# Will this change to a Trainium2 kernel pass its check?

The kernel runs 3 model parts in a row (gptneo, yuan, nllbd) on the 8 cores of one Trainium2 chip. It is written with Tile and Bass and kept as a source tree under src/, which a build step joins into one file. The check builds it, runs it in the instruction-level simulator with the race detector on, and compares the outputs with a reference. The source before the change passes.

## The change

~~~diff
--- a/src/schedule.py
+++ b/src/schedule.py
@@ -16,9 +16,9 @@
     keys_values = yuan_load.keys(k) + yuan_load.values(k)
     w_qk = [(*pair, None) for c in range(2) for pair in yuan_load.projection(k, c)]
     stream.feed(k, 0, load.up(k) + load.down(k))
-    stream.feed(k, yuan.KEY_LOADS[0], keys_values[:12], ahead=4)
+    stream.feed(k, yuan.KEY_LOADS, keys_values[:16], ahead=4)
     stream.feed(k, yuan.W_LOADS, w_qk, ahead=4)
-    stream.feed(k, yuan.KEY_LOADS[12], keys_values[12:])
+    stream.feed(k, yuan.VALUE_LOADS, keys_values[16:])
     stream.feed(k, nllbd.ATT_LOADS, [load for i in range(3) for load in nllbd_load.projection(k, i)])
     consts.make(k)
     k.act.wait_ge(k.sem["boot"], consts.BOOT)
@@ -34,10 +34,10 @@
     stream.batch(k, "w_v", yuan_load.projection(k, 2), k.act)
     vectors.emit(k)
     nllbd_vectors.emit(k)
-    for n in range(yuan.EARLY[0]):
+    for n in range(yuan.EARLY):
         keys.emit(k, n)
     finish.emit(k)
-    for n in range(yuan.EARLY[0], yuan.EARLY[1]):
+    for n in range(yuan.EARLY, 32):
         keys.emit(k, n)
 def yuan_layer(k):
     project.emit(k)
@@ -46,11 +46,7 @@
     consts.causal(k, nllbd.NEG)
     stream.batch(k, "w_o", yuan_load.w_o(k), k.pool)
     exchange.gather(k, k.at["y0_all"][:, :, :], k.at["y0"][:, :], "got_y0")
-    first = yuan.EARLY[1]
-    for n in range(32):
-        if first + n < 32:
-            keys.emit(k, first + n)
-        scores.emit(k, n)
+    scores.emit(k)
     soft.emit(k)
     values.emit(k)
     output.emit(k)
--- a/src/yuan/config.py
+++ b/src/yuan/config.py
@@ -2,9 +2,9 @@
 WIDTH, HEADS, DEPTH, PAST = 2048, 2, 128, 128
 COLS = WIDTH // 8
 EPS, SCALE = 1e-06, 0.088388348
-EARLY = 14, 24
-KEY_LOADS = (*range(END_LOADS, END_LOADS + 12), *range(END_LOADS + 16, END_LOADS + 20))
-W_LOADS = END_LOADS + 12
+EARLY = 14
+KEY_LOADS = END_LOADS
+W_LOADS = END_LOADS + 16
 VALUE_LOADS = END_LOADS + 20
 LAST_LOADS = END_LOADS + 36
 EIGHT = ("core_a", "core_b", "hbm")
--- a/src/yuan/keys.py
+++ b/src/yuan/keys.py
@@ -1,8 +1,8 @@
-from src.common import evac, pe
+from src.common import evac, exchange, pe
 from src.common.names import LOAD, RING
 from src.yuan import config
 def emit(k, n):
-    at, sem, i, bank = k.at, k.sem, config.KEY_LOADS[n // 2], k.bf16("keys", n % 4)
+    at, sem, i, bank = k.at, k.sem, config.KEY_LOADS + n // 2, k.bf16("keys", n % 4)
     k.pe.wait_ge(sem[f"ring{i % RING}"], LOAD * (i // RING + 1))
     if n >= 4:
         k.pe.wait_ge(sem["kt_dve" if n % 2 else "kt_act"], n // 2 - 1)
@@ -11,6 +11,8 @@
     out = at["kt"][:, n, :].rearrange("p (c r s) -> p c r s", c=8, r=8)
     tile = bank.rearrange("p (r c s) -> p c r s", c=8, r=8)
     engine, done = ((k.act, sem["kt_act"]), (k.dve, sem["kt_dve"]))[n % 2]
+    if n in (27, 28):
+        engine.wait_ge(sem["sent"], exchange.SENT)
     engine.wait_ge(sem["kt_pe"], n + 1)
     evac.copy(k, engine, out, tile).then_inc(done, 1)
 
--- a/src/yuan/scores.py
+++ b/src/yuan/scores.py
@@ -1,18 +1,18 @@
 from src.yuan import rotate
-def emit(k, n):
+def emit(k):
     at, sem = k.at, k.sem
-    if n == 0:
-        k.pe.wait_ge(sem["rot_dve"], rotate.SPREAD)
-        k.pe.wait_ge(sem["qkv_act"], 1)
-    k.pe.wait_ge(sem["kt_dve" if n % 2 else "kt_act"], n // 2 + 1)
+    k.pe.wait_ge(sem["rot_dve"], rotate.SPREAD)
+    k.pe.wait_ge(sem["qkv_act"], 1)
+    k.pe.wait_ge(sem["kt_act"], 16)
+    k.pe.wait_ge(sem["kt_dve"], 16)
     for h in range(2):
-        for f in range(4):
-            c = 2 * f + h
-            mm = k.pe.matmul(
-                k.psum["scores"][h][32 * f : 32 * f + 32, 0:128],
-                at["spread"][:, 4 * h + f, n * 32 : n * 32 + 32], at["kt"][:, n, c * 128 : c * 128 + 128],
-                start=n == 0, stop=n == 31, tile_position=(0, 32 * f),
-            )
-        if n == 31:
-            mm.then_inc(sem["sc_pe"], 1)
+        for n in range(32):
+            for f in range(4):
+                c = 2 * f + h
+                mm = k.pe.matmul(
+                    k.psum["scores"][h][32 * f : 32 * f + 32, 0:128],
+                    at["spread"][:, 4 * h + f, n * 32 : n * 32 + 32], at["kt"][:, n, c * 128 : c * 128 + 128],
+                    start=n == 0, stop=n == 31, tile_position=(0, 32 * f),
+                )
+        mm.then_inc(sem["sc_pe"], 1)
 
~~~

## Review

The diff emits the last 8 of the 32 key transposes ahead of yuan_layer too, reorders the stream loads, and adds a wait on sem sent with exchange.SENT for n 27 and 28. This read of src/schedule.py, the first file of the diff, is to find out in what order the stages are emitted and what stands ahead of the moved keys.

~~~text
$ cat -n src/schedule.py | sed -n '1,75p'
1	from src.common import bias, consts, exchange, pe, stream
2	from src.common.names import ACT, BF16, DVE
3	from src.gptneo import down, finish, load, norm, up
4	from src.nllbd import attend, memory, merge, mlp, plan, project as nllbd_project
5	from src.nllbd import config as nllbd
6	from src.nllbd import finish as nllbd_finish
7	from src.nllbd import load as nllbd_load
8	from src.nllbd import norm as nllbd_norm
9	from src.nllbd import vectors as nllbd_vectors
10	from src.yuan import keys, output, project, rotate, scores, soft, values, vectors
11	from src.yuan import config as yuan
12	from src.yuan import load as yuan_load
13	def gptneo_layer(k):
14	    stream.batch(k, "rows", load.rows(k), k.act)
15	    stream.batch(k, "small", load.small(k), k.act)
16	    keys_values = yuan_load.keys(k) + yuan_load.values(k)
17	    w_qk = [(*pair, None) for c in range(2) for pair in yuan_load.projection(k, c)]
18	    stream.feed(k, 0, load.up(k) + load.down(k))
19	    stream.feed(k, yuan.KEY_LOADS[0], keys_values[:12], ahead=4)
20	    stream.feed(k, yuan.W_LOADS, w_qk, ahead=4)
21	    stream.feed(k, yuan.KEY_LOADS[12], keys_values[12:])
22	    stream.feed(k, nllbd.ATT_LOADS, [load for i in range(3) for load in nllbd_load.projection(k, i)])
23	    consts.make(k)
24	    k.act.wait_ge(k.sem["boot"], consts.BOOT)
25	    consts.table(k, ACT.Gelu_apprx_tanh)
26	    norm.emit(k)
27	    stream.batch(k, "cos", yuan_load.small(k), k.pool)
28	    stream.batch(k, "small3", nllbd_load.small(k), k.pool)
29	    load.own_columns(k)
30	    consts.later(k)
31	    up.emit(k)
32	    consts.table(k, ACT.Exp)
33	    down.emit(k)
34	    stream.batch(k, "w_v", yuan_load.projection(k, 2), k.act)
35	    vectors.emit(k)
36	    nllbd_vectors.emit(k)
37	    for n in range(yuan.EARLY[0]):
38	        keys.emit(k, n)
39	    finish.emit(k)
40	    for n in range(yuan.EARLY[0], yuan.EARLY[1]):
41	        keys.emit(k, n)
42	def yuan_layer(k):
43	    project.emit(k)
44	    rotate.emit(k)
45	    bias.make(k)
46	    consts.causal(k, nllbd.NEG)
47	    stream.batch(k, "w_o", yuan_load.w_o(k), k.pool)
48	    exchange.gather(k, k.at["y0_all"][:, :, :], k.at["y0"][:, :], "got_y0")
49	    first = yuan.EARLY[1]
50	    for n in range(32):
51	        if first + n < 32:
52	            keys.emit(k, first + n)
53	        scores.emit(k, n)
54	    soft.emit(k)
55	    values.emit(k)
56	    output.emit(k)
57	def attention(k):
58	    at, sem = k.at, k.sem
59	    stream.feed(k, nllbd.ATT_LOADS + 3, nllbd_load.attention(k))
60	    nllbd_load.own_columns(k)
61	    k.pe.wait_ge(sem["causal"], 2)
62	    nllbd_norm.emit(k, 0, at["y1_all"], "got_y1")
63	    nllbd_project.own(k)
64	    k.pe.wait_ge(sem["proj_act"], 2)
65	    k.pe.wait_ge(sem["proj_dve"], 1)
66	    attend.emit(
67	        k, 0, at["qkt"][:, 0:128], at["qkt"][:, 128:256], [at["v3"]], nllbd_vectors.own(k, "b_v"),
68	        at["mixt3"][:, :], at["mixes3"][:, :, :], "got_mix3",
69	    )
70	    memory.turn(k)
71	    pe.warm(k, 2)
72	    merge.emit(k, 0, at["mixes3"], "got_mix3")
73	    memory.keys(k)
74	    pe.warm(k, 2)
75	    k.pe.wait_ge(sem["got_x2"], exchange.ALL)
~~~

schedule.py lines 40 and 41 put keys 14 to 23 after finish.emit and before project.emit, and lines 50 to 52 put keys 24 to 31 after project.emit, so keys ahead of project now grow from 24 to 32. The diff guards n 27 and 28 with exchange.SENT, so memory is likely shared there. Who places kt, who increments sent, and who reads the KEY_LOADS, W_LOADS and VALUE_LOADS counts?

~~~text
$ grep -rnE '"kt"|"sent"|SENT\b|KEY_LOADS|W_LOADS|VALUE_LOADS|EARLY|END_LOADS|kt_(act|dve|pe)' src
src/gptneo/config.py:8:END_LOADS = 17
src/schedule.py:19:    stream.feed(k, yuan.KEY_LOADS[0], keys_values[:12], ahead=4)
src/schedule.py:20:    stream.feed(k, yuan.W_LOADS, w_qk, ahead=4)
src/schedule.py:21:    stream.feed(k, yuan.KEY_LOADS[12], keys_values[12:])
src/schedule.py:37:    for n in range(yuan.EARLY[0]):
src/schedule.py:40:    for n in range(yuan.EARLY[0], yuan.EARLY[1]):
src/schedule.py:49:    first = yuan.EARLY[1]
src/schedule.py:88:    k.pool.wait_ge(sem["sent"], 8 * exchange.SENT)
src/schedule.py:103:    k.pool.wait_ge(sem["sent"], 11 * exchange.SENT)
src/schedule.py:110:        k.pool.wait_ge(k.sem["sent"], 5 * exchange.SENT)
src/common/arena.py:18:    (B, 65536, (("kt", [128, 32, 1024], BF16),)),
src/common/semaphores.py:7:    "sent",
src/common/exchange.py:2:SENT = 16
src/common/exchange.py:4:    k.pool.remote_dma_broadcast_einops(out, src, k.sem[sem], k.sem["sent"], repeat="R p c -> S p R c")
src/common/exchange.py:6:    k.pool.remote_dma_broadcast_einops(out, src, k.sem[sem], k.sem["sent"], repeat="R (j t) c -> S (R j) t c", sizes={"t": 8})
src/common/exchange.py:8:    k.pool.remote_dma_broadcast_einops(out, src, k.sem[sem], k.sem["sent"], rearrange="R p S c -> S p R c")
src/yuan/config.py:1:from src.gptneo.config import END_LOADS
src/yuan/config.py:5:EARLY = 14, 24
src/yuan/config.py:6:KEY_LOADS = (*range(END_LOADS, END_LOADS + 12), *range(END_LOADS + 16, END_LOADS + 20))
src/yuan/config.py:7:W_LOADS = END_LOADS + 12
src/yuan/config.py:8:VALUE_LOADS = END_LOADS + 20
src/yuan/config.py:9:LAST_LOADS = END_LOADS + 36
src/yuan/values.py:9:        i = config.VALUE_LOADS + g // 2
src/yuan/project.py:20:            i = config.W_LOADS + 2 * c + t // 8
src/yuan/plan.py:3:    "kt_pe", "kt_act", "kt_dve",
src/yuan/scores.py:7:    k.pe.wait_ge(sem["kt_dve" if n % 2 else "kt_act"], n // 2 + 1)
src/yuan/scores.py:13:                at["spread"][:, 4 * h + f, n * 32 : n * 32 + 32], at["kt"][:, n, c * 128 : c * 128 + 128],
src/yuan/load.py:11:    return [(k.at["kv"][:, n : n + 2, :], past[:, n : n + 2, :], ("kt_pe", n + 2)) for n in range(0, 32, 2)]
src/yuan/keys.py:5:    at, sem, i, bank = k.at, k.sem, config.KEY_LOADS[n // 2], k.bf16("keys", n % 4)
src/yuan/keys.py:8:        k.pe.wait_ge(sem["kt_dve" if n % 2 else "kt_act"], n // 2 - 1)
src/yuan/keys.py:10:    pe.transposes(k, bank, tiles).then_inc(sem["kt_pe"], 1)
src/yuan/keys.py:11:    out = at["kt"][:, n, :].rearrange("p (c r s) -> p c r s", c=8, r=8)
src/yuan/keys.py:13:    engine, done = ((k.act, sem["kt_act"]), (k.dve, sem["kt_dve"]))[n % 2]
src/yuan/keys.py:14:    engine.wait_ge(sem["kt_pe"], n + 1)
~~~

The grep shows kt placed at src/common/arena.py line 18 and sent incremented from src/common/exchange.py lines 4, 6 and 8, while schedule.py lines 88, 103 and 110 wait on it. This read of arena.py, followed from line 18, asks which tiles overlap kt and at which offsets.

~~~text
$ cat -n src/common/arena.py | sed -n '1,75p'
1	from math import prod
2	from src.common.names import BF16, F32
3	BASE, END = 16512, 229344
4	A = BASE
5	B = A + 65536
6	D = B + 65536
7	E = D + 24576
8	LANES = (
9	    (A, 65536, (("w_up", [128, 16, 1024], BF16), ("w_down", [128, 8, 2048], BF16))),
10	    (B, 2048, (("gb3", [6, 1024], BF16),)),
11	    (B + 32768, 1024, (("gb_rows", [32, 128], BF16), ("x_own", [128, 256], BF16))),
12	    (B + 40960, 24576, (
13	        ("x", [128, 2048], BF16), ("h", [128, 2048], BF16), ("ht", [128, 16, 128], BF16), ("hidt", [128, 8, 128], BF16),
14	        ("part", [128, 8, 256], BF16), ("parts", [128, 8, 256], BF16), ("b_up", [1, 1024], BF16),
15	    )),
16	    (B + 40960, 512, (("y0sq", [128, 256], BF16),)),
17	    (A, 65536, (("kv", [128, 32, 1024], BF16),)),
18	    (B, 65536, (("kt", [128, 32, 1024], BF16),)),
19	    (D, 24576, (("w_qkv", [128, 3, 8, 512], BF16),)),
20	    (E, 8192, tuple((f"turn{i}", [128, 256], F32) for i in (1, 2, 3, 4))),
21	    (E, 8192, (
22	        ("p0", [128, 128], F32), ("p1", [128, 128], F32), ("pn", [128, 256], BF16), ("pt", [128, 256], BF16),
23	        ("pd", [128, 8, 256], BF16),
24	    )),
25	    (E, 8192, (("y1_all", [128, 16, 70], F32),)),
26	    (E + 8192, 16384, (("spread", [128, 8, 1024], BF16),)),
27	    (D, 24576, (("pick", [8, 8, 128], BF16), ("causal", [128, 128], BF16))),
28	    (E + 8192, 16384, (
29	        ("mixes3", [128, 8, 128], BF16), ("mixesc", [128, 8, 128], BF16), ("parts3", [128, 8, 128], BF16),
30	        ("all_x2", [128, 8, 70], F32), ("all_x3", [128, 8, 70], F32), ("y2_all", [128, 8, 128], BF16),
31	    )),
32	    (B, 65536, (
33	        ("w_att", [128, 4, 8, 128], BF16), ("w_o3", [128, 8, 128], BF16), ("w_co3", [128, 8, 128], BF16),
34	        ("w_up3", [128, 8, 512], BF16), ("w_down3", [128, 4, 1024], BF16),
35	    )),
36	    (A, 65536, (
37	        ("mem", [128, 3, 1024], BF16), ("memt", [128, 8, 384], BF16), ("w_ck", [128, 8, 128], BF16),
38	        ("w_cv", [128, 8, 128], BF16), ("h3", [128, 1024], BF16), ("ht3", [128, 8, 128], BF16), ("mv3", [128, 2], F32),
39	        ("rstd3", [128, 1], F32), ("qkt", [128, 256], BF16), ("qct", [128, 128], BF16), ("v3", [128, 128], BF16),
40	        ("p3", [128, 2, 384], BF16), ("inv3", [128, 2, 128], BF16), ("pt3", [128, 2, 384], BF16),
41	        ("shift3", [128, 2], F32), ("tot3", [128, 2], F32), ("mixt3", [128, 128], BF16), ("mixtc", [128, 128], BF16),
42	        ("own_x2", [128, 128], F32), ("msg_x2", [128, 70], F32), ("msg_x3", [128, 70], F32),
43	        ("own_x3", [128, 128], F32), ("x_own3", [128, 64], F32), ("hidt3", [128, 512], BF16),
44	        ("part3", [128, 8, 128], BF16), ("y2", [128, 128], BF16),
45	    )),
46	    (E + 24576, END - E - 24576, (
47	        ("ident", [128, 128], BF16), ("perm", [128, 128], BF16), ("unperm", [128, 128], BF16), ("ones", [1, 128], BF16),
48	        ("mhalf", [128, 1], F32), ("spare", [128, 1], F32), ("own8", [128, 8], F32),
49	        ("gb", [128, 32], F32), ("b_down", [1, 256], BF16), ("g_next", [1, 256], BF16), ("g_next32", [128, 2], F32),
50	        ("stats", [128, 4, 6], F32), ("mv", [128, 2], F32), ("rstd", [128, 1], F32), ("y0", [128, 256], BF16),
51	        ("msg0", [128, 129], F32), ("msgs0", [128, 8, 129], F32), ("y0_all", [128, 8, 256], BF16),
52	        ("w_o", [128, 16, 256], BF16), ("turns", [1, 192], BF16), ("cos", [128, 128], F32), ("sin", [128, 64], F32),
53	        ("ms", [128, 1], F32), ("rs", [128, 1], F32), ("rsq", [128, 1], F32), ("q16", [128, 256], BF16),
54	        ("v16", [128, 256], BF16), ("s_new", [128, 2], F32), ("p_new", [128, 2], F32), ("shift", [128, 2], F32),
55	        ("sum", [128, 2], F32), ("tot", [128, 2], F32), ("diag0", [128, 128], BF16), ("diag1", [128, 128], BF16),
56	        ("mixt", [128, 256], BF16), ("mixes", [128, 8, 256], BF16), ("y1", [128, 2, 70], F32),
57	        ("gb3f", [128, 6, 8], F32), ("own3t", [128, 6], F32), ("up3t", [128, 4], F32), ("kct", [128, 384], BF16),
58	        ("vc", [128, 384], BF16), ("own3", [6, 128], BF16), ("cols3", [3, 128], BF16), ("up3", [4, 128], BF16),
59	    )),
60	)
61	def spots():
62	    out = {}
63	    for base, room, tensors in LANES:
64	        at = base
65	        for name, shape, dtype in tensors:
66	            out[name] = (at, shape, dtype)
67	            at += -(-prod(shape[1:]) * (4 if dtype == F32 else 2) // 32) * 32
68	        assert at <= base + room, (tensors[0][0], at - base, room)
69	    return out
70	def place(nc, name, offset, shape, dtype):
71	    return nc.alloc_sbuf_tensor_at(name, shape, dtype, offset=offset)
~~~

The kt slice n lies at B plus 2048 times n, so by lines 12 to 18 n 24 and 25 cover ht, 26 hidt, 27 and 28 part, 29 and 30 parts, 31 b_up, and 20 also y0sq. Old keys from 24 on came after project. Who reads and writes these tiles, on which engine?

~~~text
$ grep -rnE 'at\["(part|parts|ht|hidt|b_up|x|h|y0sq)"\]|at\[name|exchange\.(scatter|gather|[a-z_]+)\(|got_parts|got_part' src
src/gptneo/down.py:12:                k.psum["down1"][n][:, :], at["hidt"][:, j, :], at["w_down"][:, j, n * 512 : n * 512 + 512],
src/gptneo/down.py:19:        out = at["part"][:, 2 * n : 2 * n + 2, :].rearrange("p a c -> p (a c)")
src/gptneo/down.py:24:    exchange.scatter(k, at["parts"][:, :, :], at["part"][:, :, :], "got_parts")
src/gptneo/norm.py:7:    pieces = [at["x"][:, 512 * c : 512 * c + 512] for c in range(4)]
src/gptneo/norm.py:10:    norms.centre(k, at["h"], pieces, at["mv"], at["rstd"][:, 0:1], sem["n1_dve"], 7)
src/gptneo/norm.py:20:            k.bf16("turn1", t // 4)[:, t % 4 * 128 : t % 4 * 128 + 128], at["h"][:, t * 128 : t * 128 + 128], at["ident"][:, :]
src/gptneo/norm.py:29:            evac.affine(k, engine, at["ht"][:, t, :], tile, gain, bias).then_inc(done, 1)
src/gptneo/plan.py:7:    "got_parts", "got_y0t", "got_y0",
src/gptneo/up.py:16:                at["w_up"][:, t, j * 128 : j * 128 + 128], at["ht"][:, t, :],
src/gptneo/up.py:23:            at["b_up"][:, j * 128 : j * 128 + 128], at["ones"][:, :],
src/gptneo/up.py:31:            at["hidt"][:, 4 * half : 4 * half + 4, :], k.psum["hid1"][half][:, :].rearrange("p (j n) -> p j n", j=4),
src/gptneo/finish.py:9:    k.pe.wait_ge(sem["got_parts"], exchange.ALL)
src/gptneo/finish.py:11:        mm = k.pe.matmul(acc, at["perm"][:, :], at["parts"][:, r, :], start=False, stop=r == 7)
src/gptneo/finish.py:17:        at["y0sq"][:, :], at["y0"][:, :], ACT.Square, accum_out=at["msg0"][:, 128:129]
src/gptneo/finish.py:34:    exchange.gather(k, at["msgs0"][:, :, :], at["msg0"][:, :], "got_y0t")
src/gptneo/load.py:6:    out = [(k.at["x"][:, :], k.ins["gptneo_x"][:, :], None)]
src/gptneo/load.py:19:        (k.at["b_up"][:, :], k.ins["gptneo_b_up"][:].unsqueeze(0)),
src/nllbd/mlp.py:40:    exchange.scatter(k, at["parts3"][:, :, :], at["part3"][:, :, :], "got_parts3")
src/nllbd/merge.py:27:    exchange.gather(k, at[f"all_x{u + 2}"][:, :, :], msg[:, :], f"got_x{u + 2}")
src/nllbd/plan.py:10:    "got_mix3", "got_x2", "got_mixc", "got_x3", "got_parts3", "got_y2",
src/nllbd/finish.py:8:    k.pe.wait_ge(sem["got_parts3"], exchange.ALL)
src/nllbd/finish.py:14:    exchange.gather(k, at["y2_all"][:, :, :], at["y2"][:, :], "got_y2")
src/nllbd/attend.py:44:    exchange.gather_rows(k, mixes, mixt, arrived)
src/nllbd/load.py:20:    return [(k.at[name + "3"][:, :, :], tiles(k, name), gate)]
src/schedule.py:48:    exchange.gather(k, k.at["y0_all"][:, :, :], k.at["y0"][:, :], "got_y0")
src/schedule.py:113:            k.sp.clobber_nop([k.sp.lower_ap(k.at[name + "_all"][:, :, :])])
src/common/kit.py:17:        return self.at[name][:, :, :].rearrange("p a c -> p (a c)")
src/yuan/soft.py:7:    col = lambda name, h: at[name][:, h : h + 1]
src/yuan/output.py:6:    exchange.gather(k, at["mixes"][:, :, :], at["mixt"][:, :], "got_mix")
src/yuan/output.py:25:    flat = [at[name][:, :, :].rearrange("p n c -> p (n c)") for name in ("y1_all", "y1")]
src/yuan/output.py:26:    exchange.gather(k, flat[0].rearrange("p (r c) -> p r c", r=8), flat[1], "got_y1")
src/yuan/rotate.py:17:    split = lambda name: at[name][:, :].rearrange("p (h t e) -> p h t e", h=2, t=2)
~~~

part is sent by the scatter at down.py line 24 and parts is read by PE at finish.py line 11. finish.py line 34 sends msg0 by a gather, which exchange.py line 4 also counts on sent. This read of finish.py asks what stands on Pool before that second send and which steps follow the read of parts.

~~~text
$ cat -n src/gptneo/finish.py | sed -n '1,60p'
1	from src.common import exchange
2	from src.common.names import ACT, BF16, OP
3	def emit(k):
4	    at, sem = k.at, k.sem
5	    acc = k.psum["y0"][0][:, 0:256]
6	    k.pe.wait_ge(sem["x_own"], 16)
7	    k.pe.matmul(acc, at["perm"][:, :], at["x_own"][:, :], start=True, stop=False)
8	    k.pe.matmul(acc, at["ones"][:, :], at["b_down"][:, :], start=False, stop=False)
9	    k.pe.wait_ge(sem["got_parts"], exchange.ALL)
10	    for r in range(8):
11	        mm = k.pe.matmul(acc, at["perm"][:, :], at["parts"][:, r, :], start=False, stop=r == 7)
12	    mm.then_inc(sem["sum_pe"], 1)
13	    k.dve.wait_ge(sem["sum_pe"], 1)
14	    k.dve.tensor_copy(at["y0"][:, :], acc).then_inc(sem["sum_dve"], 1)
15	    k.act.wait_ge(sem["sum_dve"], 1)
16	    k.act.activation(
17	        at["y0sq"][:, :], at["y0"][:, :], ACT.Square, accum_out=at["msg0"][:, 128:129]
18	    ).then_inc(sem["sum_act"], 1)
19	    k.pe.wait_ge(sem["sum_dve"], 1)
20	    k.pe.wait_ge(sem["vec_dve"], 3)
21	    for i in range(2):
22	        k.pe.transpose(
23	            k.bf16("y0t")[:, i * 128 : i * 128 + 128], at["y0"][:, i::2], at["ident"][:, :]
24	        ).then_inc(sem["sum_pe"], 1)
25	    k.dve.wait_ge(sem["vec_dve"], 3)
26	    k.dve.wait_ge(sem["sum_pe"], 3)
27	    for i in range(2):
28	        k.dve.tensor_scalar(
29	            at["msg0"][:, i * 64 : i * 64 + 64].bitcast(BF16), k.bf16("y0t")[:, i * 128 : i * 128 + 128],
30	            at["g_next32"][:, i : i + 1], None, op0=OP.mult,
31	        ).then_inc(sem["sum_dve"], 1)
32	    k.pool.wait_ge(sem["sum_act"], 1)
33	    k.pool.wait_ge(sem["sum_dve"], 3)
34	    exchange.gather(k, at["msgs0"][:, :, :], at["msg0"][:, :], "got_y0t")
~~~

The lines of the grep name part, parts and the scatter at down.py lines 19 and 24 but not the waits between them. This read of down.py asks which engines evict into part, which PE reads of hidt come first and what Pool waits for before the scatter.

~~~text
$ cat -n src/gptneo/down.py | sed -n '1,30p'
1	from src.common import evac, exchange
2	from src.common.names import LOAD, RING
3	from src.gptneo import config
4	def emit(k):
5	    at, sem = k.at, k.sem
6	    for j in range(8):
7	        i = config.DOWN_LOADS + j
8	        k.pe.wait_ge(sem[f"ring{i % RING}"], LOAD * (i // RING + 1))
9	        k.pe.wait_ge(sem["up_act"], 1 + j // 4)
10	        for n in range(4):
11	            mm = k.pe.matmul(
12	                k.psum["down1"][n][:, :], at["hidt"][:, j, :], at["w_down"][:, j, n * 512 : n * 512 + 512],
13	                start=j == 0, stop=j == 7,
14	            )
15	            if j == 7:
16	                mm.then_inc(sem["down_pe"], 1)
17	    for n in range(4):
18	        engine, done = ((k.act, sem["down_act"]), (k.dve, sem["down_dve"]))[n % 2]
19	        out = at["part"][:, 2 * n : 2 * n + 2, :].rearrange("p a c -> p (a c)")
20	        engine.wait_ge(sem["down_pe"], n + 1)
21	        evac.copy(k, engine, out, k.psum["down1"][n][:, :]).then_inc(done, 1)
22	    k.pool.wait_ge(sem["down_act"], 2)
23	    k.pool.wait_ge(sem["down_dve"], 2)
24	    exchange.scatter(k, at["parts"][:, :, :], at["part"][:, :, :], "got_parts")
~~~

Pool's scatter waits for the evictions of part, and the msg0 gather waits for sum_act 1 and sum_dve 3 alone at finish.py lines 32 to 33, with no wait on sent between. This read of exchange.py, followed from the grep's lines 2 to 8, asks how each send counts on sent and whether it waits for the previous send.

~~~text
$ cat -n src/common/exchange.py | sed -n '1,30p'
1	ALL = 16
2	SENT = 16
3	def gather(k, out, src, sem):
4	    k.pool.remote_dma_broadcast_einops(out, src, k.sem[sem], k.sem["sent"], repeat="R p c -> S p R c")
5	def gather_rows(k, out, src, sem):
6	    k.pool.remote_dma_broadcast_einops(out, src, k.sem[sem], k.sem["sent"], repeat="R (j t) c -> S (R j) t c", sizes={"t": 8})
7	def scatter(k, out, src, sem):
8	    k.pool.remote_dma_broadcast_einops(out, src, k.sem[sem], k.sem["sent"], rearrange="R p S c -> S p R c")
~~~

Both sends count on sent, and exchange.py lines 1 to 8 hold no wait between them. What do the docs say of the order of two remote broadcasts: does each count on the local semaphore in steps per queue, and do they finish in issue order?

~~~text
$ grep -rnE 'remote_dma_broadcast|local_sem|lsem' docs
(library or docs, not printed)
~~~

docs/trainium-docs/engines/05-dma-engines.md line 181 names the local semaphore of a remote send but does not give the steps; the question of order stays open. Where in lib/concourse is the broadcast defined, and which lines speak of its local count and order of completion?

~~~text
$ grep -rnE 'def remote_dma_broadcast|local_sem.{0,60}(increment|by|\+|16|2|order)|(increment|order).{0,80}local_sem' lib/concourse
(library or docs, not printed)
~~~

The grep pointed to lib/concourse/bass.py line 811 and lib/concourse/bass_core_rust.pyi line 284 as definitions of the broadcast, without its counting. This read of bass.py around line 811 asks how many counts one broadcast adds to the local semaphore, and whether two broadcasts may interleave them.

~~~text
$ cat -n lib/concourse/bass.py | sed -n '805,860p'
(library or docs, not printed)
~~~

bass.py lines 811 to 846 wrap the two access patterns and hand the arguments on, so the count and order of sends are not shown there; the grep also pointed to bass_core_rust.pyi line 284. This read asks whether its text gives the count per send and the order of completion of two sends.

~~~text
$ cat -n lib/concourse/bass_core_rust.pyi | sed -n '284,345p'
(library or docs, not printed)
~~~

The grep also pointed to docs/trainium-docs/engines/05-dma-engines.md line 181. This read asks which rule surrounds that line for a wait on a count lower than the total of issued sends.

~~~text
$ cat -n docs/trainium-docs/engines/05-dma-engines.md | sed -n '150,200p'
(library or docs, not printed)
~~~

05-dma-engines.md line 152 says, of DMAs counted by then_inc in steps of 16, that with two of them in flight on one semaphore a wait meant for the first can pass before its data has landed, since early counts of the second help to reach it; the pyi stub gave no text on order. For sent, the threshold 16 stands while two sends may be in flight. Open: stream.feed and the PSUM banks, which were not read. Does the check report the race on sent?

## Verdict

1. The change emits keys 24 to 31 before project, moves the weight loads behind the key loads, and batches the scores.
2. kt slice n lies at B + 2048n (arena.py line 18). By lines 12 to 14, from B + 40960, slices 24 and 25 cover ht, 26 hidt, 27 and 28 part, 29 and 30 parts, 31 b_up.
3. ht, hidt and b_up are closed for PE reads by program order: keys.py makes ACT and DVE wait on kt_pe, which PE raises after its up and down work. parts is closed: finish.py lines 11 to 15 order PE's reads before DVE and, through sum_dve, ACT.
4. part is read by the core's own scatter (down.py line 24). The wait on got_parts (finish.py line 9) is no wait on sent. Before, keys 27 and 28 followed project; now the added wait for sent at 16 is the guard.
5. That guard weighs most. The msg0 gather (finish.py line 34) also counts on sent (exchange.py line 4). Pool waits only for sum_act and sum_dve there (lines 32 and 33), not for sent. Nothing read orders the scatter's completion before the gather's counts, so a mix of both can reach 16 while part is still being read. The wait likely comes out as a semaphore race.
6. The new load indices agree: 16 keys, 4 weights, values at +20. Open: a queue block from gates inside stream.feed, and PSUM sharing of keys with project; both weigh less.

Forecast: semaphore race.

## The check

~~~text
tile_stack_gptneo_yuan_nllbd.py: 45 modules, 1173 lines
E   concourse.bass_interp.WorkerRaceCondition: Worker process crashed during simulation: 2 (exit code 1), 3 (exit code 1), 4 (exit code 1), 6 (exit code 1), 7 (exit code 1)
E   Worker 2 raised bass_rust.SemaphoreRace: DVE (I-1062) waits for semaphore $109 sent >= 16, which can be met by Pool (I-671) (incremented it to 16) and also by Pool (I-894) (incremented it to 32): on hardware the wait may pass after either.
E   (The other workers' errors are in this exception's `raised`, and on stderr.)
1 failed
~~~

## Finding the cause

The check answered the question: DVE's wait for sent at 16 can be met by Pool I-671 and I-894. Does check.log name other failures, such as the same wait on ACT for n 28, another tile or another semaphore, beside this one?

~~~text
$ grep -rnE 'Race|raised|Deadlock|waits for semaphore|RuntimeError|conflicting|uninitialized' check.log
29:bass_rust.SemaphoreRace: DVE (I-1062) waits for semaphore $109 sent >= 16, which can be met by Pool (I-671) (incremented it to 16) and also by Pool (I-894) (incremented it to 32): on hardware the wait may pass after either.
43:bass_rust.SemaphoreRace: DVE (I-1062) waits for semaphore $109 sent >= 16, which can be met by Pool (I-671) (incremented it to 16) and also by Pool (I-894) (incremented it to 32): on hardware the wait may pass after either.
57:bass_rust.SemaphoreRace: DVE (I-1062) waits for semaphore $109 sent >= 16, which can be met by Pool (I-671) (incremented it to 16) and also by Pool (I-894) (incremented it to 32): on hardware the wait may pass after either.
71:bass_rust.SemaphoreRace: DVE (I-1062) waits for semaphore $109 sent >= 16, which can be met by Pool (I-671) (incremented it to 16) and also by Pool (I-894) (incremented it to 32): on hardware the wait may pass after either.
85:bass_rust.SemaphoreRace: DVE (I-1062) waits for semaphore $109 sent >= 16, which can be met by Pool (I-671) (incremented it to 16) and also by Pool (I-894) (incremented it to 32): on hardware the wait may pass after either.
99:E   concourse.bass_interp.WorkerRaceCondition: Worker process crashed during simulation: 2 (exit code 1), 3 (exit code 1), 4 (exit code 1), 6 (exit code 1), 7 (exit code 1)
100:E   Worker 2 raised bass_rust.SemaphoreRace: DVE (I-1062) waits for semaphore $109 sent >= 16, which can be met by Pool (I-671) (incremented it to 16) and also by Pool (I-894) (incremented it to 32): on hardware the wait may pass after either.
101:E   (The other workers' errors are in this exception's `raised`, and on stderr.)
~~~

check.log lines 29 to 101 name one race, five copies of it plus the summary: DVE I-1062 on sent. The review left stream.feed and the PSUM banks open. Which lines of src name the keys banks, or define feed and its ahead argument?

~~~text
$ grep -rnE '"keys"|def feed|ahead|sc_pe|def bf16|"scores"|"down1"|"proj"' src
src/gptneo/down.py:12:                k.psum["down1"][n][:, :], at["hidt"][:, j, :], at["w_down"][:, j, n * 512 : n * 512 + 512],
src/gptneo/down.py:21:        evac.copy(k, engine, out, k.psum["down1"][n][:, :]).then_inc(done, 1)
src/nllbd/project.py:12:            mm = k.pe.matmul(k.psum["proj"][c][:, 0:128], lhst, rhs, start=n == 0, stop=n == 7)
src/nllbd/project.py:15:    q, kt, v = (bank[:, 0:128] for bank in k.psum["proj"])
src/nllbd/project.py:27:        mm = k.pe.matmul(k.psum["proj"][0][:, 0:128], at["w_att"][:, 3, t, :], at["ht3"][:, t, :], start=n == 0, stop=n == 7)
src/nllbd/project.py:30:    q = k.psum["proj"][0][:, 0:128]
src/nllbd/load.py:18:    return [(k.at["w_att"][:, i, :, :], tiles(k, ("w_q", "w_k", "w_v", "w_cq")[i]), ("sc_pe", 2))]
src/schedule.py:19:    stream.feed(k, yuan.KEY_LOADS, keys_values[:16], ahead=4)
src/schedule.py:20:    stream.feed(k, yuan.W_LOADS, w_qk, ahead=4)
src/common/kit.py:14:    def bf16(self, name, i=0):
src/common/banks.py:5:    "down1": (0, 1, 2, 3),
src/common/banks.py:10:    "keys": (4, 5, 6, 7),
src/common/banks.py:13:    "scores": (0, 1),
src/common/banks.py:17:    "proj": (0, 1, 2),
src/common/stream.py:2:def feed(k, first, loads, ahead=6):
src/common/stream.py:6:        if i >= ahead:
src/common/stream.py:7:            k.sp.wait_ge(k.sem[f"ring{(i - ahead) % RING}"], LOAD * ((i - ahead) // RING + 1))
src/yuan/soft.py:8:    scores = [bank[:, 0:128] for bank in k.psum["scores"]]
src/yuan/soft.py:11:        k.dve.wait_ge(sem["sc_pe"], h + 1)
src/yuan/plan.py:6:    "sc_pe", "soft_dve", "soft_act",
src/yuan/scores.py:13:                    k.psum["scores"][h][32 * f : 32 * f + 32, 0:128],
src/yuan/scores.py:17:        mm.then_inc(sem["sc_pe"], 1)
src/yuan/keys.py:5:    at, sem, i, bank = k.at, k.sem, config.KEY_LOADS + n // 2, k.bf16("keys", n % 4)
~~~

banks.py gives keys banks 4 to 7 and scores banks 0 and 1, and stream.py lines 2 to 7 make a load wait for one ahead places earlier; the grep did not show every entry of banks.py. Which PSUM tensors share banks 4 to 7?

~~~text
$ cat -n src/common/banks.py | sed -n '1,40p'
1	PLAN = {
2	    "gain1": (4,),
3	    "turn1": (0, 1, 2, 3),
4	    "hid1": (4, 5),
5	    "down1": (0, 1, 2, 3),
6	    "turns": (2,),
7	    "columns": (3,),
8	    "y0": (0,),
9	    "y0t": (1,),
10	    "keys": (4, 5, 6, 7),
11	    "qkv": (3, 0, 1),
12	    "qt": (2,),
13	    "scores": (0, 1),
14	    "mix": (2,),
15	    "y1": (3,),
16	    "turn3": (6, 7),
17	    "proj": (0, 1, 2),
18	    "scores_own": (3, 0),
19	    "weights": (6, 7),
20	    "mix3": (1,),
21	    "mem": (6, 7),
22	    "merge": (4,),
23	    "mem_keys": (2,),
24	    "mem_values": (0,),
25	    "scores_mem": (3, 2),
26	    "hid3": (0, 1),
27	    "down3": (2, 3),
28	    "y2": (6,),
29	    "awake": (5,),
30	}
~~~

The grep pointed to stream.py lines 2 to 7 for feed, whose gates were left open in the review. How do the loads wait on ring semaphores and on gates, and on which queue do they run?

~~~text
$ cat -n src/common/stream.py | sed -n '1,30p'
1	from src.common.names import LOAD, RING
2	def feed(k, first, loads, ahead=6):
3	    for i, (dst, src, gate) in enumerate(loads, first):
4	        if gate:
5	            k.sp.wait_ge(k.sem[gate[0]], gate[1])
6	        if i >= ahead:
7	            k.sp.wait_ge(k.sem[f"ring{(i - ahead) % RING}"], LOAD * ((i - ahead) // RING + 1))
8	        k.sp.dma_start(dst, src).then_inc(k.sem[f"ring{i % RING}"], LOAD)
9	def batch(k, sem, loads, engine):
10	    for dst, src in loads:
11	        engine.dma_start(dst, src).then_inc(k.sem[sem], 16)
~~~

banks.py lists the PSUM banks and stream.py the waits of the loads; the banks that project writes were not shown. project.py line 20 takes a load index from W_LOADS. Which banks does project write?

~~~text
$ cat -n src/yuan/project.py | sed -n '1,50p'
1	from src.common import exchange
2	from src.common.names import ACT, BF16, LOAD, OP, RING
3	from src.yuan import config
4	def emit(k):
5	    at, sem = k.at, k.sem
6	    k.dve.wait_ge(sem["got_y0t"], exchange.ALL)
7	    k.dve.tensor_reduce(at["ms"][:, :], at["msgs0"][:, :, 128], axis=k.x_axis, op=OP.add).then_inc(sem["rms"], 1)
8	    k.dve.wait_ge(sem["rms"], 1)
9	    k.dve.tensor_scalar(
10	        at["ms"][:, :], at["ms"][:, :], 1.0 / config.WIDTH, config.EPS, op0=OP.mult, op1=OP.add
11	    ).then_inc(sem["rms"], 1)
12	    k.pool.wait_ge(sem["rms"], 2)
13	    k.pool.tensor_tensor(at["rs"][:, :], at["ms"][:, :], at["mhalf"][:, :], OP.pow).then_inc(sem["rms"], 1)
14	    k.dve.wait_ge(sem["rms"], 3)
15	    k.dve.tensor_scalar(at["rsq"][:, :], at["rs"][:, :], config.SCALE, None, op0=OP.mult).then_inc(sem["rms"], 1)
16	    k.pe.wait_ge(sem["got_y0t"], exchange.ALL)
17	    for t in range(16):
18	        xt = at["msgs0"][:, t // 2, t % 2 * 64 : t % 2 * 64 + 64].bitcast(BF16)
19	        for c in range(3):
20	            i = config.W_LOADS + 2 * c + t // 8
21	            if t % 8 == 0 and c == 2:
22	                k.pe.wait_ge(sem["w_v"], 16 * 2)
23	            elif t % 8 == 0:
24	                k.pe.wait_ge(sem[f"ring{i % RING}"], LOAD * (i // RING + 1))
25	            w = at["w_qkv"][:, c, t // 2, t % 2 * 256 : t % 2 * 256 + 256]
26	            mm = k.pe.matmul(k.psum["qkv"][c][:, 0:256], xt, w, start=t == 0, stop=t == 15)
27	            if t == 15:
28	                mm.then_inc(sem["qkv_pe"], 1)
29	    k.act.wait_ge(sem["rms"], 3)
30	    k.act.wait_ge(sem["qkv_pe"], 3)
31	    k.act.activation(at["v16"][:, :], k.psum["qkv"][2][:, 0:256], ACT.Copy, scale=at["rs"][:, :]).then_inc(sem["qkv_act"], 1)
~~~

banks.py lines 10, 11 and 13 keep keys on banks 4 to 7 apart from qkv and scores; stream.py lines 3 to 8 put gate and ring waits on SP, and project.py shows no PSUM write to keys banks. The question for this run: does a Pool wait for sent before the msg0 gather remove the race, with no further failure?

The message names DVE I-1062 waiting for sent at 16, which Pool I-671 raises to 16 and Pool I-894 to 32. The added lines in keys.py make DVE for n 27 and ACT for n 28 wait for exchange.SENT before overwriting part. I-671 is likely the scatter of part (down.py line 24) and I-894 the gather of msg0 (finish.py line 34), both counting on sent through exchange.py. Pool issues the gather after sum_act 1 and sum_dve 3, which say nothing of the scatter's end, so counts of both sends can together reach 16 while part is still being read. A Pool wait for sent at 16 before the gather leaves the scatter as the one source of the first 16 counts and keeps the early keys.

~~~diff
--- a/src/gptneo/finish.py
+++ b/src/gptneo/finish.py
@@ -31,5 +31,6 @@
         ).then_inc(sem["sum_dve"], 1)
     k.pool.wait_ge(sem["sum_act"], 1)
     k.pool.wait_ge(sem["sum_dve"], 3)
+    k.pool.wait_ge(sem["sent"], exchange.SENT)
     exchange.gather(k, at["msgs0"][:, :, :], at["msg0"][:, :], "got_y0t")
 
~~~

The kernel likely passes: with the msg0 gather issued after sent reaches 16, DVE and ACT can meet their waits through the scatter alone. The added Pool wait closes no cycle in the lines read, since the scatter stands ahead of it on Pool. No other failure is expected.

~~~text
tile_stack_gptneo_yuan_nllbd.py: 45 modules, 1174 lines
Relative error of output 0 in the simulator: 2.730e-03
Relative error of output 1 in the simulator: 3.980e-03
Relative error of output 2 in the simulator: 6.624e-03
1 passed
~~~

## Why

In arena.py, slices 27 and 28 of kt lie on part. The change made DVE (n 27) and ACT (n 28) wait in keys.py for sent at 16 before overwriting part. The scatter of part (down.py line 24) and the gather of msg0 (finish.py line 34) both count on sent, and Pool did not wait for sent between them. The check raised SemaphoreRace: DVE's wait could be met by Pool I-671 or I-894. Matching these numbers to the two sends is an inference; ACT's wait was not named. With one Pool wait for sent at 16 added before the gather, and nothing else changed, the check passed.

In these runs, DVE's wait for the first send's count failed while Pool issued a second send on that semaphore without waiting for that count, and held once Pool waited for it.

Read before the verdict: src/schedule.py:1-75, src/common/arena.py:1-75, src/gptneo/finish.py:1-60, src/gptneo/down.py:1-30, src/common/exchange.py:1-30, lib/concourse/bass.py:805-860, lib/concourse/bass_core_rust.pyi:284-345, docs/trainium-docs/engines/05-dma-engines.md:150-200.
